# Will this change to a Trainium2 kernel pass its check?

The kernel runs 3 model parts in a row (granite350, mixerl, yuan) on the 8 cores of one Trainium2 chip. It is written with Tile and Bass and kept as a source tree under src/, which a build step joins into one file. The check builds it, runs it in the instruction-level simulator with the race detector on, and compares the outputs with a reference. The source before the change passes.

## The change

~~~diff
--- a/src/common/consts.py
+++ b/src/common/consts.py
@@ -11,27 +11,23 @@
         self.half = region("half", [128, 1], F32, 4)
         self.zeros = region("zeros", [128, 256], BF, 2)
         self.raw = region("raw", [32, 128], BF, 2)
-        self.gains = region("gains", [128, 32], BF, 2)
+        self.gains = [region(f"gains{i}", [128, 16], BF, 2) for i in range(2)]
         self.cols = region("cols", [128, 64], F32, 4)
         self.gain_parts, self.row_parts = [], []
     def gain(self, src, order):
         i = len(self.gain_parts)
-        self.gain_parts.append((self.gains[:, 8 * i : 8 * i + 8], src.rearrange(order, p=128, k=8 if "h" not in order else 4)))
+        self.gain_parts.append((self.gains[i // 2][:, 8 * (i % 2) : 8 * (i % 2) + 8], src.rearrange(order, p=128, k=8 if "h" not in order else 4)))
         return self.cols[:, 8 * i : 8 * i + 8]
     def turned(self, src):
         at, n = sum(b - a for a, b, _ in self.row_parts), src.shape[0] // 128
         self.row_parts.append((at, at + n, src))
         return self.cols[:, 32 + at : 32 + at + n]
-    def load_gains(self, S, eng, sem, a, b):
+    def gain_loads(self, a, b):
         for dst, src in self.gain_parts[a:b]:
-            if len(src.shape) == 3:
-                dst = dst.rearrange("p (h k) -> p h k", h=2)
-            eng.dma_start(out=dst, in_=src).then_inc(sem, 16)
-        return sem, S.loading(sem, self.gains, 16 * (b - a))
-    def load_rows(self, S, eng, sem):
+            yield dst.rearrange("p (h k) -> p h k", h=2) if len(src.shape) == 3 else dst, src
+    def row_loads(self):
         for a, b, src in self.row_parts:
-            eng.dma_start(out=self.raw[a:b, :], in_=src.rearrange("(k p) -> k p", p=128)).then_inc(sem, 16)
-        return sem, S.loading(sem, self.raw, 16 * len(self.row_parts))
+            yield self.raw[a:b, :], src.rearrange("(k p) -> k p", p=128)
     def build(self, S, nc, pid):
         p, g, big = S.pool, nc.gpsimd, self.big
         p.settle(g.memset(self.ident[:], 0.0))
@@ -56,9 +52,9 @@
         n = self.row_parts[-1][1]
         out = bank.bitcast(BF)[:, 0:n]
         S.dve.wait(S.pe, S.pe.mark(nc.tensor.transpose(out, self.raw[0:n, :], self.ident[0:n, 0:n])))
-        nc.vector.tensor_copy(self.cols[:, 16:32], self.gains[:, 16:32])
+        nc.vector.tensor_copy(self.cols[:, 16:32], self.gains[1][:])
         done = S.dve.settle(nc.vector.tensor_copy(self.cols[:, 32 : 32 + n], out))
         S.leave(S.pe, self.raw)
-        S.leave(S.dve, self.gains)
+        S.leave(S.dve, self.gains[1])
         return done
 
--- a/src/common/section.py
+++ b/src/common/section.py
@@ -17,7 +17,6 @@
         self.tc, self.name, self.done = tc, name, {}
         nc = tc.nc
         self.pe, self.act, self.dve, self.pool = (Line(e, s) for e, s in zip((nc.tensor, nc.scalar, nc.vector, nc.gpsimd), sems))
-        self.loads = {}
     def __enter__(self):
         self.body = self.tc.tile_critical(name=self.name, done=self.done)
         self.body.__enter__()
@@ -30,10 +29,6 @@
     def leave(self, line, *tensors):
         if line.n:
             self.done.setdefault((line.sem, line.n), []).extend(t[:] for t in tensors)
-    def loading(self, sem, tensor, count=16):
-        self.loads[sem] = self.loads.get(sem, 0) + count
-        self.done.setdefault((sem, self.loads[sem]), []).append(tensor[:])
-        return self.loads[sem]
 class Beats:
     def __init__(self, tc):
         self.tc, self.k = tc, 0
--- a/src/common/stream.py
+++ b/src/common/stream.py
@@ -3,32 +3,27 @@
 RINGS = 16
 class Stream:
     def __init__(self, arena, tc):
-        self.nc, self.arena, self.n = tc.nc, arena, 0
+        self.tc, self.nc, self.arena, self.n, self.batches = tc, tc.nc, arena, 0, 0
         self.sems = [tc.alloc_semaphore(f"ring{i}") for i in range(RINGS)]
-        self.plan, self.tiles, self.due = [], {}, {}
+        self.plan, self.tiles = [], {}
     def add(self, name, shape, parts):
         self.plan.append((name, shape, parts))
-    def issue(self, S, upto, credits=()):
-        credits = dict(credits)
-        while True:
+    def batch(self, *items, behind=()):
+        self.batches += 1
+        done = {}
+        with self.tc.tile_critical(name=f"stream{self.batches}", done=done):
+            if behind:
+                self.nc.sync.keepalive_nop([self.nc.sync.lower_ap(b[:]) for b in behind])
+            for item in items:
+                for eng, tile, sem, copies in self._upto(item) if isinstance(item, str) else [item]:
+                    for out, src in copies:
+                        eng.dma_start(out=out, in_=src).then_inc(sem, 16)
+                    done.setdefault((sem, 16 * len(copies)), []).append(tile[:])
+    def _upto(self, last):
+        name = None
+        while name != last:
             name, shape, parts = self.plan[self.n]
-            sem, slot = self.sems[self.n % RINGS], self.n % SLOTS
-            tile = self.arena.place(name, shape, BF, SLOT * slot)
-            if name in credits:
-                self.nc.sync.wait_ge(S.pe.sem, credits[name])
-            for src, part in parts:
-                self.nc.sync.dma_start(out=part(tile), in_=src).then_inc(sem, 16)
-            self.tiles[name] = tile
-            self.due[name] = (S, sem, S.loading(sem, tile, 16 * len(parts)))
+            tile = self.tiles[name] = self.arena.place(name, shape, BF, SLOT * (self.n % SLOTS))
+            yield self.nc.sync, tile, self.sems[self.n % RINGS], [(part(tile), src) for src, part in parts]
             self.n += 1
-            if name == upto:
-                return
-    def pause(self, *buffers):
-        self.nc.sync.keepalive_nop([self.nc.sync.lower_ap(b[:]) for b in buffers])
-    def need(self, S, line, name):
-        sect, sem, value = self.due[name]
-        if sect is S and line.met.get(sem, 0) < value:
-            line.eng.wait_ge(sem, value)
-            line.met[sem] = value
-        return self.tiles[name]
 
--- a/src/granite350/attention.py
+++ b/src/granite350/attention.py
@@ -9,14 +9,16 @@
 def run(S, nc, k):
     m, c, ar = k.g, k.consts, k.arena
     k.attn = st = State()
-    st.vx_ready = keys.values(S, nc, k)
     for q, mark in enumerate(keys.turn(S, nc, k, 0)):
         st.ready[q] = [mark]
+    rotated = query.rotate(S, nc, k, 1, S.pool, nc.gpsimd)
+    st.max_done[-2] = st.max_done[-1] = S.dve.n
     for t in scores.ORDER:
         scores.unit(S, nc, k, 0, t)
     for q, mark in enumerate(keys.turn(S, nc, k, 1)):
-        st.ready[2 + q] = [mark, query.turn(S, nc, k, 2 + q, (S.pe, 0))]
+        st.ready[2 + q] = [mark, query.turn(S, nc, k, 2 + q, rotated)]
         st.bank_free[q] = st.ready[2 + q][1]
+    st.vx_ready = keys.values(S, nc, k)
     scores.rows(S, nc, k, 0)
     for marks in st.ready.values():
         for mark in marks:
@@ -31,7 +33,8 @@
     flip(S, nc, k, 1)
     S.leave(S.pe, m.kall, m.kT, m.qT, m.mrow, m.vx, m.qr, m.mixN, c.ident, c.mask, c.maskT, *m.p)
     S.leave(S.act, m.kT, m.qT, *m.p)
-    S.leave(S.dve, m.kT, m.mrow, m.mixN, m.mixT, m.small)
+    S.leave(S.dve, m.kT, m.qT, m.mrow, m.mixN, m.mixT, m.small, m.rope_a, m.rope_b, k.cos, k.sin)
+    S.leave(S.pool, m.qr, m.rope_a, m.rope_b)
 def flip(S, nc, k, kp):
     m, c, st = k.g, k.consts, k.attn
     S.pe.wait(S.dve, st.max_done[15])
--- a/src/granite350/front.py
+++ b/src/granite350/front.py
@@ -4,12 +4,9 @@
 from src.common.types import ACT, ALU, BF
 from src.granite350 import config as C
 from src.granite350 import plan, rope
-def load(S, nc, k, *names):
-    tiles = {"x": k.g.x, "cos": k.cos, "sin": k.sin}
-    for name in names:
-        rows = k.w[name].rearrange("(j c i) d -> j c i d", c=8, i=C.OWN)[:, bass.ds(k.pid_sp, 1), :, :]
-        nc.sync.dma_start(out=tiles[name][:], in_=rows).then_inc(k.sems[name], 16)
-        k.loaded[name] = (k.sems[name], S.loading(k.sems[name], tiles[name]))
+def own_rows(k, name, tile):
+    rows = k.w[name].rearrange("(j c i) d -> j c i d", c=8, i=C.OWN)[:, bass.ds(k.pid_sp, 1), :, :]
+    return k.nc.sync, tile, k.sems[name], [(tile[:], rows)]
 def run(S, nc, k):
     m, c, ar = k.g, k.consts, k.arena
     ident, mask = c.build(S, nc, k.pid_pool)
@@ -20,16 +17,13 @@
     S.pe.wait(S.pool, ident)
     S.pe.wait(S.dve, zeros)
     warm.keep(S, nc, k, 5, 10)
-    nc.vector.wait_ge(*k.loaded["gains"])
-    S.dve.settle(nc.vector.tensor_copy(c.cols[:, 0:16], c.gains[:, 0:16]))
-    nc.scalar.wait_ge(*k.loaded["x"])
+    S.dve.settle(nc.vector.tensor_copy(c.cols[:, 0:16], c.gains[0][:]))
     ss = norms.square_sum(S, nc, m.junk0[:], m.x[:], k.ss1)
     S.pool.wait(S.act, ss)
     r1 = norms.rsqrt(S, nc, k.r1, k.ss1, 1 / C.DIM, C.EPS, c.half[:])
     S.pool.wait(S.pool, r1)
     S.pool.wait(S.dve, rest)
     S.pool.settle(nc.gpsimd.memset(m.kT[64:65], 1.0))
-    nc.tensor.wait_ge(*k.loaded["x"])
     flipped = []
     for h in range(2):
         out = ar.bank(h).bitcast(BF)
@@ -40,7 +34,7 @@
         flipped.append(S.dve.mark(nc.vector.tensor_tensor(m.hT[:, 4 * h : 4 * h + 4, :], src, gain, op=ALU.mult)))
     warm.keep(S, nc, k, 5, 8)
     c.turn_masks(S, nc, ar.bank(4), mask)
-    wkv = k.stream.need(S, S.pe, "wkv")
+    wkv = k.stream.tiles["wkv"]
     done = []
     for n in range(2):
         for h in range(2):
@@ -50,8 +44,6 @@
         done.append(t)
     S.dve.wait(S.pe, done[0])
     S.dve.wait(S.pool, r1)
-    nc.vector.wait_ge(*k.loaded["cos"])
-    nc.vector.wait_ge(*k.loaded["sin"])
     a, b = m.rope_a[:, 0:256], m.rope_b[:, 0:256]
     S.dve.settle(rope.products(nc, k, ar.bank(2)[:, 0:256], a, b))
     S.dve.mark(rope.combine(nc.vector, m.kr[:], a, b))
@@ -59,7 +51,7 @@
     S.act.wait(S.pool, r1)
     S.act.mark(nc.scalar.activation(m.v[:], ar.bank(3)[:, 0:256], ACT.Copy, scale=k.r1))
     S.leave(S.pe, m.x, m.hT, wkv, c.ident, c.maskT, c.zeros, *ar.pairs[0:3])
-    S.leave(S.dve, m.hT, m.kr, m.rope_a, m.rope_b, m.vx, m.qT, m.kT, m.small, c.cols, c.gains, c.mask, c.zeros, k.cos, k.sin, *ar.pairs[0:3])
+    S.leave(S.dve, m.hT, m.kr, m.rope_a, m.rope_b, m.vx, m.qT, m.kT, m.small, c.cols, c.gains[0], c.mask, c.zeros, k.cos, k.sin, *ar.pairs[0:3])
     S.leave(S.act, m.x, m.junk0, m.small, m.v, ar.pairs[1])
     S.leave(S.pool, c.ident, c.half, c.tri, c.maskT, m.kT, m.small)
 
--- a/src/granite350/mixout.py
+++ b/src/granite350/mixout.py
@@ -7,13 +7,13 @@
     done = []
     for n in range(2):
         for kp in range(2):
-            wo = k.stream.need(S, S.pe, f"w_o{kp}")
+            wo = k.stream.tiles[f"w_o{kp}"]
             for mark in st.mix_ready[kp]:
                 S.pe.wait(*mark)
             for g in range(4):
                 last = nc.tensor.matmul(ar.bank(4 + n), lhsT=m.mixT[:, kp, g, :], rhs=wo[:, g, 512 * n : 512 * n + 512], start=kp + g == 0, stop=kp == 1 and g == 3)
         done.append(S.pe.mark(last))
-    k.wo_done = done[1]
+    S.leave(S.pe, *[k.stream.tiles[f"w_o{n}"] for n in range(2)])
     rows, flips = [], []
     for n in range(2):
         half = slice(512 * n, 512 * n + 512)
@@ -40,7 +40,7 @@
     nc.gpsimd.tensor_copy(m.xo[:, 0:1024], m.xs[:])
     k.r2_ready = S.pool.settle(norms.power(S, nc, k.r2, k.ss2, 1 / C.DIM, C.EPS, c.half[:]))
     S.pool.mark(nc.gpsimd.tensor_copy(factors(m.xo), k.r2))
-    S.leave(S.pe, m.mixT, m.x1b, *[k.stream.tiles[f"w_o{n}"] for n in range(2)])
+    S.leave(S.pe, m.mixT, m.x1b)
     S.leave(S.dve, m.xs, m.x, m.x1, m.x1b, c.cols)
     S.leave(S.act, m.x1b, m.junk, m.mixT)
     S.leave(S.pool, m.xs, m.xo, m.small, c.half)
--- a/src/granite350/mlp.py
+++ b/src/granite350/mlp.py
@@ -15,22 +15,22 @@
 def carry(k):
     k.hid_ready = dict.fromkeys(k.hid_ready, 0)
     k.silu_done = dict.fromkeys(k.silu_done, 0)
-def hidden(S, nc, k, b, ready=(0, 0), fill=None):
+def hidden(S, nc, k, b, ready=(0, 0)):
     m = k.g
     rows, factor = ((m.xs, k.r2), (m.xr, factors(m.xr)))[b]
     for q, name in enumerate(("w_gate", "w_up")):
         marks = _products(S, nc, k, b, q, name, rows[:, 0:1024].rearrange("p (k t) -> p k t", k=8), ready)
-        k.gate_up_done[b, q] = S.pe.n
+        if b:
+            S.leave(S.pe, *[k.stream.tiles[f"{name}{h}"] for h in range(2)])
         for n in range(2):
             (_silu, _product)[q](S, nc, k, 2 * b + n, marks[n], factor)
         if (b, q) == (1, 0):
             flip(S, nc, k, 0)
             flip(S, nc, k, 1)
-            fill()
 def _products(S, nc, k, b, q, name, rows, ready):
     marks = []
     for h in range(2):
-        w = k.stream.need(S, S.pe, f"{name}{h}")
+        w = k.stream.tiles[f"{name}{h}"]
         S.pe.wait(S.dve, ready[h])
         for n in range(2):
             out = k.arena.bank(4 * b + 2 * q + n)
@@ -62,7 +62,7 @@
 def _down(S, nc, k, b, n):
     m = k.g
     for f in range(2):
-        w = k.stream.need(S, S.pe, f"w_down{f}")
+        w = k.stream.tiles[f"w_down{f}"]
         S.pe.wait(*k.hidT_ready[2 * b + f])
         pairs = [(m.hidT[:, 2 * b + f, i, :], w[:, i, 512 * n : 512 * n + 512]) for i in range(4)]
         mark = accumulate(S, nc, k.arena.bank(4 + 2 * b + n), pairs, first=f == 0, last=f == 1)
@@ -82,8 +82,7 @@
             S.act.mark(nc.scalar.activation(m.part[:, half], ar.bank(6 + n), ACT.Copy, scale=C.RESIDUAL))
         else:
             S.dve.mark(nc.vector.tensor_scalar(m.part[:, half], ar.bank(6 + n), C.RESIDUAL, None, op0=ALU.mult))
-    names = [f"{w}{h}" for w in ("w_gate", "w_up", "w_down") for h in range(2)]
-    S.leave(S.pe, m.xr, m.hidT, *m.hid, k.consts.ident, *[k.stream.tiles[n] for n in names], *ar.pairs)
+    S.leave(S.pe, m.xr, m.hidT, *m.hid, k.consts.ident, *[k.stream.tiles[f"w_down{h}"] for h in range(2)], *ar.pairs)
     S.leave(S.dve, m.xr, m.x1, m.hidT, m.part, *m.hid, *m.sg, *ar.pairs)
     S.leave(S.act, m.xr, m.hidT, m.part, *m.sg, *ar.pairs)
 def rest(S, nc, k):
--- a/src/granite350/query.py
+++ b/src/granite350/query.py
@@ -5,29 +5,28 @@
     m, ar = k.g, k.arena
     done = {}
     for h in range(2):
-        wq = k.stream.need(S, S.pe, f"w_q{h}")
+        wq = k.stream.tiles[f"w_q{h}"]
         for i in range(4):
             for n in range(2):
                 last = nc.tensor.matmul(ar.bank(n), lhsT=m.hT[:, 4 * h + i, :], rhs=wq[:, i, 512 * n : 512 * n + 512], start=h + i == 0, stop=h == 1 and i == 3)
                 if h == 1 and i == 3:
                     done[n] = S.pe.mark(last)
     warm.keep(S, nc, k, 5, 12)
-    for n in range(2):
-        half = slice(512 * n, 512 * n + 512)
-        a, b = m.rope_a[:, half], m.rope_b[:, half]
-        S.dve.wait(S.pe, done[n])
-        if n == 0:
-            S.dve.settle(rope.products(nc, k, ar.bank(n), a, b))
-            k.rotated = S.dve.mark(rope.combine(nc.vector, m.qr[:, half], a, b))
-            for kv in range(2):
-                turn(S, nc, k, kv, (S.dve, k.rotated))
-        else:
-            S.pool.wait(S.dve, S.dve.mark(rope.products(nc, k, ar.bank(n), a, b)))
-            S.pool.mark(rope.combine(nc.gpsimd, m.qr[:, half], a, b))
+    k.q_done = done
+    ready = rotate(S, nc, k, 0, S.dve, nc.vector)
+    for kv in range(2):
+        turn(S, nc, k, kv, ready)
     S.leave(S.pe, m.hT, m.qr, k.consts.ident, k.consts.zeros, ar.pairs[0], ar.pairs[2], ar.pairs[3], *[k.stream.tiles[f"w_q{n}"] for n in range(2)])
     S.leave(S.dve, m.rope_a, m.rope_b, m.qr, m.qT, m.small, k.cos, k.sin, ar.pairs[0], ar.pairs[3])
     S.leave(S.act, m.qT, ar.pairs[3])
-    S.leave(S.pool, m.qr, m.rope_a, m.rope_b)
+def rotate(S, nc, k, n, line, eng):
+    m = k.g
+    half = slice(512 * n, 512 * n + 512)
+    a, b = m.rope_a[:, half], m.rope_b[:, half]
+    if n == 0:
+        S.dve.wait(S.pe, k.q_done[0])
+    line.wait(S.dve, S.dve.mark(rope.products(nc, k, k.arena.bank(n), a, b)))
+    return line, line.mark(rope.combine(eng, m.qr[:, half], a, b))
 def turn(S, nc, k, kv, ready):
     m, c = k.g, k.consts
     line, copy = ((S.act, nc.scalar.copy), (S.dve, nc.vector.tensor_copy))[kv % 2]
--- a/src/mixerl/channels.py
+++ b/src/mixerl/channels.py
@@ -21,7 +21,7 @@
         k.hT_ready[j] = (line, line.mark(copy(m.hT[:, :, 128 * j : 128 * j + 128], out.rearrange("p (i t) -> p i t", i=8))))
 def up(S, nc, k, group):
     m, ar = k.m, k.arena
-    w = k.stream.need(S, S.pe, "m_up")
+    w = k.stream.tiles["m_up"]
     for j in group:
         S.pe.wait(*k.hT_ready[j])
     cols = slice(128 * group[0], 128 * group[-1] + 128)
@@ -33,7 +33,7 @@
         k.gelu_done.append(S.act.mark(nc.scalar.activation(m.gc[:, n, cols], out, ACT.Gelu_apprx_tanh, bias=m.b_up[:, n : n + 1])))
 def down(S, nc, k, group, part):
     m, ar = k.m, k.arena
-    w = k.stream.need(S, S.pe, "m_down")
+    w = k.stream.tiles["m_down"]
     for mark in k.gelu_done:
         S.pe.wait(S.act, mark)
     for mark in k.hT_ready.values():
--- a/src/mixerl/fold.py
+++ b/src/mixerl/fold.py
@@ -1,7 +1,7 @@
 from src.common.types import ALU
 def run(S, nc, k):
     m, ar = k.m, k.arena
-    w = k.stream.need(S, S.pe, "m_up")
+    w = k.stream.tiles["m_up"]
     bias = S.dve.mark(nc.vector.tensor_copy(k.b_c16[:], k.b_c))
     S.pe.wait(S.dve, bias)
     out = ar.bank(7)[:, 0:4]
--- a/src/mixerl/tokens.py
+++ b/src/mixerl/tokens.py
@@ -4,7 +4,7 @@
     for vec, op in ((k.g_t, ALU.mult), (k.b_t, ALU.add)):
         t = S.dve.settle(nc.vector.tensor_tensor(m.ht[:], m.ht[:], vec[:].unsqueeze(1).broadcast_to((128, 3, 128)), op=op))
     S.pe.wait(S.dve, t)
-    w = k.stream.need(S, S.pe, "m_tok")
+    w = k.stream.tiles["m_tok"]
     up, down = w[:, 0:1536].rearrange("p (k n) -> p k n", k=3), w[:, 1536:3072].rearrange("p (k n) -> p k n", k=4)
     gelu = []
     for n in range(4):
--- a/src/schedule.py
+++ b/src/schedule.py
@@ -11,8 +11,8 @@
 from src.granite350 import attention, front, mixout, mlp, query
 from src.granite350 import config as granite_config
 from src.granite350 import plan as granite_plan
-from src.mixerl import channels, fold, hand, output, tokens
-from src.mixerl import config as mixer_config
+from src.mixerl import channels, hand, output, tokens
+from src.mixerl import fold as mixer_fold
 from src.mixerl import plan as mixer_plan
 from src.yuan import fold as yuan_fold
 from src.yuan import hidden
@@ -21,7 +21,7 @@
 from src.yuan import plan as yuan_plan
 def setup(tc, ins, stack):
     nc = tc.nc
-    k = SimpleNamespace(loaded={}, gate_up_done={})
+    k = SimpleNamespace(nc=nc)
     k.arena = ar = Arena(nc, stack)
     k.w = {n.removeprefix("granite350_"): v for n, v in ins.items() if n.startswith("granite350_")}
     mw = {n.removeprefix("mixerl_"): v for n, v in ins.items() if n.startswith("mixerl_")}
@@ -33,7 +33,7 @@
     k.cos, k.sin = region("cos", [128, 32], BF, 2), region("sin", [128, 32], BF, 2)
     k.g_t, k.b_t, k.b_dn = (region(n, [128, 128], BF, 2) for n in ("g_t", "b_t", "b_dn"))
     k.b_c16 = region("b_c16", [128, 8], BF, 2)
-    k.rows = [(k.g_t, mw["g_t0"]), (k.b_t, mw["b_t0"]), (k.b_dn, mw["b_c0down"])]
+    k.rows = {"g_t": (k.g_t, mw["g_t0"]), "b_t": (k.b_t, mw["b_t0"]), "b_dn": (k.b_dn, mw["b_c0down"])}
     k.g_a, k.g_m = (c.gain(k.w[n], granite_plan.ORDER) for n in ("g_a", "g_m"))
     k.g_c, k.b_c = (c.gain(mw[n], "(p k) -> p k") for n in ("g_c0", "b_c0"))
     k.b_tu, k.b_td, k.b_up, k.g_y = (c.turned(v) for v in (mw["b_tu0"], mw["b_td0"], mw["b_c0up"], yw["g_m"]))
@@ -43,65 +43,61 @@
     mixer_plan.loads(k.stream, mw)
     yuan_plan.loads(k.stream, yw)
     k.beats = Beats(tc)
-    k.sems = {n: tc.alloc_semaphore(f"in_{n}") for n in ("x", "cos", "sin", "gains", "late", "rows", "own")}
+    k.sems = {n: tc.alloc_semaphore(f"in_{n}") for n in ("x", "cos", "sin", "gains", "late", "rows", *k.rows)}
     return k
 def run(tc, ins, outs):
     nc = tc.nc
     with ExitStack() as stack:
         k = setup(tc, ins, stack)
-        g, m, y, ar = k.g, k.m, k.y, k.arena
+        g, m, y, c = k.g, k.m, k.y, k.consts
         buffers = [g.kall, g.vall, g.xr, g.got, m.xt, m.ht, m.x2full, *m.got, *m.y1, *y.got, y.y0, *y.y2]
         stack.enter_context(tc.manual_schedule())
         ex = Exchange(tc, stack, buffers, 16)
+        gains = [(eng, c.gains[i], k.sems[n], list(c.gain_loads(2 * i, 2 * i + 2))) for i, (eng, n) in enumerate(((nc.scalar, "gains"), (nc.sync, "late")))]
+        rows = (nc.sync, c.raw, k.sems["rows"], list(c.row_loads()))
+        own = [(nc.sync, tile, k.sems[n], [(tile[:], src[:].unsqueeze(0).broadcast_to((128, 128)))]) for n, (tile, src) in k.rows.items()]
+        cos, sin = (front.own_rows(k, n, t) for n, t in (("cos", k.cos), ("sin", k.sin)))
+        k.stream.batch(gains[0], front.own_rows(k, "x", g.x), "wkv", cos, sin, "w_q1", gains[1], rows, *own)
         with k.beats.section("granite_front") as S:
-            k.loaded["gains"] = k.consts.load_gains(S, nc.scalar, k.sems["gains"], 0, 2)
-            front.load(S, nc, k, "x")
-            k.stream.issue(S, "wkv")
-            front.load(S, nc, k, "cos", "sin")
-            k.stream.issue(S, "w_q1")
-            late(S, nc, k)
             front.run(S, nc, k)
         ex.send(g.kall[:], g.kr[:], repeat="R (j i) f -> S (R i) j f", sizes={"i": 16})
         ex.send(g.vall[:], g.v[:], repeat="R (j i) f -> S (R i) j f", sizes={"i": 16})
         with k.beats.section("granite_query") as S:
             query.project(S, nc, k)
+        k.stream.batch("y_in1", behind=(g.kall, g.vall))
         with k.beats.section("granite_own") as S:
-            k.stream.pause(g.kall, g.vall)
-            k.stream.issue(S, "y_in1")
             attention.run(S, nc, k)
             mixout.run(S, nc, k)
-            k.stream.issue(S, "y_in3", {"y_in2": k.wo_done})
             mlp.own(S, nc, k)
         ex.pair(g.xr[:], g.xo[:])
+        k.stream.batch("y_in3")
+        fold(nc, k, 0, 2)
         with k.beats.section("granite_other") as S:
             mlp.carry(k)
-            S.act.wait(S.dve, k.consts.turn_rows(S, nc, ar.bank(3)))
-            yuan_fold.run(S, nc, k, range(0, 2))
-            mlp.hidden(S, nc, k, 1, fill=lambda: yuan_fold.run(S, nc, k, range(2, 4)))
-            k.stream.issue(S, "y_in7", {f"y_in{4 + i}": k.gate_up_done[1, i // 2] for i in range(4)})
+            mlp.hidden(S, nc, k, 1)
             mlp.down(S, nc, k)
         ex.pair(g.got[:], g.part[:])
+        k.stream.batch("y_in7")
         with k.beats.section("granite_rest") as S:
             mlp.rest(S, nc, k)
-        early = slice(0, granite_config.EARLY)
         with k.beats.section("granite_output") as S:
             mlp.output(S, nc, k)
+        early = slice(0, granite_config.EARLY)
         ex.send(m.xt[:], g.y0[early, :], rearrange="R (j i) (S f) -> S (R i) j f", sizes={"i": 16})
         with k.beats.section("mixer_hand") as S:
             hand.run(S, nc, k)
         ex.send(m.ht[:], m.hn[early, :], rearrange="R (j i) (S f) -> S (R i) j f", sizes={"i": 16})
         with k.beats.section("mixer_wait") as S:
             between(S, nc, k)
-            yuan_fold.run(S, nc, k, range(4, 6))
+        fold(nc, k, 2, 5)
         with k.beats.section("mixer_tokens") as S:
             tokens.run(S, nc, k)
         ex.send(m.x2full[:].rearrange("p c j f -> p c (j f)"), m.x2b[:].rearrange("p j f -> p (j f)"), repeat="R p f -> S p R f")
         with k.beats.section("mixer_fold") as S:
-            fold.run(S, nc, k)
-            yuan_fold.run(S, nc, k, range(6, 8))
+            mixer_fold.run(S, nc, k)
+        fold(nc, k, 5, 8)
+        k.stream.batch("y_down2", behind=(m.x2full,))
         with k.beats.section("mixer_channels0") as S:
-            k.stream.pause(m.x2full)
-            k.stream.issue(S, "y_down2")
             channels.first(S, nc, k)
         ex.send(flat(m.got[0]), flat(m.part[0], True), rearrange="R p (S f) -> S p R f")
         with k.beats.section("mixer_channels1") as S:
@@ -136,12 +132,9 @@
     S.pe.mark(nc.tensor.matmul(k.arena.bank(7)[:, 0:128], lhsT=c.ident[:], rhs=c.ident[:], start=True, stop=True))
     S.leave(S.pe, c.ident, c.zeros, k.arena.pairs[3])
     S.leave(S.pool, c.ident, c.ident32)
-def late(S, nc, k):
-    k.consts.load_gains(S, nc.sync, k.sems["late"], 2, 4)
-    k.consts.load_rows(S, nc.sync, k.sems["rows"])
-    for tile, src in k.rows:
-        nc.sync.dma_start(out=tile[:], in_=src[:].unsqueeze(0).broadcast_to((128, 128))).then_inc(k.sems["own"], 16)
-        S.loading(k.sems["own"], tile)
+def fold(nc, k, a, b):
+    with k.beats.section(f"yuan_fold{a}") as S:
+        yuan_fold.run(S, nc, k, range(a, b))
 def flat(tile, whole=False):
     return tile[:].rearrange("p c j f -> p (c j f)" if whole else "p c j f -> p c (j f)")
 def store(nc, k, outs):
--- a/src/yuan/fold.py
+++ b/src/yuan/fold.py
@@ -1,11 +1,10 @@
 from src.common.types import ACT, ALU
 def run(S, nc, k, blocks):
     for i in blocks:
-        w = k.stream.need(S, S.act, f"y_in{i}")
+        w = k.stream.tiles[f"y_in{i}"]
         second = w[:, 2:4, :].rearrange("p a n -> p (a n)")
         first = w[:, 0:2, :].rearrange("p a n -> p (a n)")
         t = S.act.mark(nc.scalar.activation(second, second, ACT.Copy, scale=k.g_y[:, 8 + i : 9 + i]))
-        k.stream.need(S, S.dve, f"y_in{i}")
         S.dve.wait(S.act, t)
         S.dve.mark(nc.vector.scalar_tensor_tensor(first, first, k.g_y[:, i : i + 1], second, op0=ALU.mult, op1=ALU.add))
         S.leave(S.act, w, k.consts.cols)
--- a/src/yuan/hidden.py
+++ b/src/yuan/hidden.py
@@ -4,7 +4,7 @@
 def run(S, nc, k):
     m, ar = k.y, k.arena
     k.hid_done = []
-    w = [k.stream.need(S, S.pe, f"y_in{i}") for i in range(8)]
+    w = [k.stream.tiles[f"y_in{i}"] for i in range(8)]
     for mark in k.yT_ready:
         S.pe.wait(*mark)
     for b, (a, n) in enumerate(C.HID):
@@ -31,7 +31,7 @@
         bank = ar.bank(4 * (1 - t) + q)
         pairs = []
         for b, (a, n) in enumerate(C.HID):
-            w = k.stream.need(S, S.pe, f"y_down{b // 2}")
+            w = k.stream.tiles[f"y_down{b // 2}"]
             if t == 0:
                 S.pe.wait(S.dve, k.hid_done[b])
             pairs.append((m.hid[0:n, b, 128 * t : 128 * t + 128], w[0:n, b % 2, 512 * q : 512 * q + 512]))
~~~

## Review

The change drops the line in granite_other of src/schedule.py that called turn_rows and shows no added call in its place. This grep asks where turn_rows, k.g_y, k.b_tu, k.b_td, k.b_up and the turned columns are called and read across src/.

~~~text
$ grep -rnE 'turn_rows|turned\(|g_y|b_tu|b_td|b_up|\.cols|gains|g_m\b|g_c\b|b_c\b' src
src/schedule.py:37:    k.g_a, k.g_m = (c.gain(k.w[n], granite_plan.ORDER) for n in ("g_a", "g_m"))
src/schedule.py:38:    k.g_c, k.b_c = (c.gain(mw[n], "(p k) -> p k") for n in ("g_c0", "b_c0"))
src/schedule.py:39:    k.b_tu, k.b_td, k.b_up, k.g_y = (c.turned(v) for v in (mw["b_tu0"], mw["b_td0"], mw["b_c0up"], yw["g_m"]))
src/schedule.py:46:    k.sems = {n: tc.alloc_semaphore(f"in_{n}") for n in ("x", "cos", "sin", "gains", "late", "rows", "own")}
src/schedule.py:57:            k.loaded["gains"] = k.consts.load_gains(S, nc.scalar, k.sems["gains"], 0, 2)
src/schedule.py:78:            S.act.wait(S.dve, k.consts.turn_rows(S, nc, ar.bank(3)))
src/schedule.py:140:    k.consts.load_gains(S, nc.sync, k.sems["late"], 2, 4)
src/common/consts.py:14:        self.gains = region("gains", [128, 32], BF, 2)
src/common/consts.py:15:        self.cols = region("cols", [128, 64], F32, 4)
src/common/consts.py:19:        self.gain_parts.append((self.gains[:, 8 * i : 8 * i + 8], src.rearrange(order, p=128, k=8 if "h" not in order else 4)))
src/common/consts.py:20:        return self.cols[:, 8 * i : 8 * i + 8]
src/common/consts.py:21:    def turned(self, src):
src/common/consts.py:24:        return self.cols[:, 32 + at : 32 + at + n]
src/common/consts.py:25:    def load_gains(self, S, eng, sem, a, b):
src/common/consts.py:30:        return sem, S.loading(sem, self.gains, 16 * (b - a))
src/common/consts.py:55:    def turn_rows(self, S, nc, bank):
src/common/consts.py:59:        nc.vector.tensor_copy(self.cols[:, 16:32], self.gains[:, 16:32])
src/common/consts.py:60:        done = S.dve.settle(nc.vector.tensor_copy(self.cols[:, 32 : 32 + n], out))
src/common/consts.py:62:        S.leave(S.dve, self.gains)
src/granite350/front.py:23:    nc.vector.wait_ge(*k.loaded["gains"])
src/granite350/front.py:24:    S.dve.settle(nc.vector.tensor_copy(c.cols[:, 0:16], c.gains[:, 0:16]))
src/granite350/front.py:62:    S.leave(S.dve, m.hT, m.kr, m.rope_a, m.rope_b, m.vx, m.qT, m.kT, m.small, c.cols, c.gains, c.mask, c.zeros, k.cos, k.sin, *ar.pairs[0:3])
src/granite350/mixout.py:29:        gain = k.g_m[:, 4 * n : 4 * n + 4].unsqueeze(2).broadcast_to((128, 4, 128))
src/granite350/mixout.py:44:    S.leave(S.dve, m.xs, m.x, m.x1, m.x1b, c.cols)
src/mixerl/tokens.py:15:        gelu.append(S.act.mark(nc.scalar.activation(m.gt[:, n, :], out, ACT.Gelu_apprx_tanh, bias=k.b_tu[:, n : n + 1])))
src/mixerl/tokens.py:25:        last = nc.vector.scalar_tensor_tensor(m.x2b[:, j, :], ar.bank(4 + j)[:, 0:128], k.b_td[:, j : j + 1], m.xt[:, j, :], op0=ALU.add, op1=ALU.add)
src/mixerl/tokens.py:29:        last = nc.vector.scalar_tensor_tensor(m.x2[:, j, :], ar.bank(4 + j)[:, 0:128], k.b_td[:, j : j + 1], m.xt[:, j, :], op0=ALU.add, op1=ALU.add)
src/mixerl/tokens.py:33:    S.leave(S.act, m.gt, k.consts.cols, *ar.pairs[0:2])
src/mixerl/tokens.py:34:    S.leave(S.dve, m.ht, m.xt, m.x2, k.consts.cols, k.g_t, k.b_t, k.b_dn, *ar.pairs[2:4])
src/mixerl/plan.py:20:        b_up=at("small2", "b_up", [128, 4], F32, 256),
src/mixerl/channels.py:33:        k.gelu_done.append(S.act.mark(nc.scalar.activation(m.gc[:, n, cols], out, ACT.Gelu_apprx_tanh, bias=m.b_up[:, n : n + 1])))
src/mixerl/channels.py:57:    S.leave(S.act, m.hT, m.gc, m.b_up, m.part[0], *ar.pairs)
src/mixerl/channels.py:67:    S.leave(S.act, m.gc, m.b_up, m.part[1], *ar.pairs[0:3])
src/mixerl/fold.py:5:    bias = S.dve.mark(nc.vector.tensor_copy(k.b_c16[:], k.b_c))
src/mixerl/fold.py:12:    nc.vector.tensor_tensor(m.b_up[:], out, k.b_up, op=ALU.add)
src/mixerl/fold.py:14:        last = nc.vector.tensor_scalar(w[:, i, :], w[:, i, :], k.g_c[:, i : i + 1], None, op0=ALU.mult)
src/mixerl/fold.py:17:    S.leave(S.dve, w, k.b_c16, m.b_up, k.consts.cols, ar.pairs[3])
src/yuan/fold.py:7:        t = S.act.mark(nc.scalar.activation(second, second, ACT.Copy, scale=k.g_y[:, 8 + i : 9 + i]))
src/yuan/fold.py:10:        S.dve.mark(nc.vector.scalar_tensor_tensor(first, first, k.g_y[:, i : i + 1], second, op0=ALU.mult, op1=ALU.add))
src/yuan/fold.py:11:        S.leave(S.act, w, k.consts.cols)
(41 lines in all)
~~~

The grep lists one caller of turn_rows, src/schedule.py line 78, which the change deletes; the columns of cols that turn_rows writes may lose their writer. What does the present run order in src/schedule.py show around that call? Bank 1 under rotate is a hazard to weigh too.

~~~text
$ cat -n src/schedule.py | sed -n '20,99p'
20	from src.yuan import output as yuan_output
21	from src.yuan import plan as yuan_plan
22	def setup(tc, ins, stack):
23	    nc = tc.nc
24	    k = SimpleNamespace(loaded={}, gate_up_done={})
25	    k.arena = ar = Arena(nc, stack)
26	    k.w = {n.removeprefix("granite350_"): v for n, v in ins.items() if n.startswith("granite350_")}
27	    mw = {n.removeprefix("mixerl_"): v for n, v in ins.items() if n.startswith("mixerl_")}
28	    yw = {n.removeprefix("yuan_"): v for n, v in ins.items() if n.startswith("yuan_")}
29	    k.pid_sp, k.pid_pool = nc.sync.partition_id(), nc.gpsimd.partition_id()
30	    k.g, k.m, k.y = granite_plan.tensors(ar), mixer_plan.tensors(ar), yuan_plan.tensors(ar)
31	    region = Region(ar, CONST, RECV)
32	    k.consts = c = Consts(region, granite_config.BIG)
33	    k.cos, k.sin = region("cos", [128, 32], BF, 2), region("sin", [128, 32], BF, 2)
34	    k.g_t, k.b_t, k.b_dn = (region(n, [128, 128], BF, 2) for n in ("g_t", "b_t", "b_dn"))
35	    k.b_c16 = region("b_c16", [128, 8], BF, 2)
36	    k.rows = [(k.g_t, mw["g_t0"]), (k.b_t, mw["b_t0"]), (k.b_dn, mw["b_c0down"])]
37	    k.g_a, k.g_m = (c.gain(k.w[n], granite_plan.ORDER) for n in ("g_a", "g_m"))
38	    k.g_c, k.b_c = (c.gain(mw[n], "(p k) -> p k") for n in ("g_c0", "b_c0"))
39	    k.b_tu, k.b_td, k.b_up, k.g_y = (c.turned(v) for v in (mw["b_tu0"], mw["b_td0"], mw["b_c0up"], yw["g_m"]))
40	    k.ss1, k.r1, k.ss2, k.r2 = (k.g.small[:, i : i + 1] for i in range(4))
41	    k.stream = Stream(ar, tc)
42	    granite_plan.loads(k.stream, k.w)
43	    mixer_plan.loads(k.stream, mw)
44	    yuan_plan.loads(k.stream, yw)
45	    k.beats = Beats(tc)
46	    k.sems = {n: tc.alloc_semaphore(f"in_{n}") for n in ("x", "cos", "sin", "gains", "late", "rows", "own")}
47	    return k
48	def run(tc, ins, outs):
49	    nc = tc.nc
50	    with ExitStack() as stack:
51	        k = setup(tc, ins, stack)
52	        g, m, y, ar = k.g, k.m, k.y, k.arena
53	        buffers = [g.kall, g.vall, g.xr, g.got, m.xt, m.ht, m.x2full, *m.got, *m.y1, *y.got, y.y0, *y.y2]
54	        stack.enter_context(tc.manual_schedule())
55	        ex = Exchange(tc, stack, buffers, 16)
56	        with k.beats.section("granite_front") as S:
57	            k.loaded["gains"] = k.consts.load_gains(S, nc.scalar, k.sems["gains"], 0, 2)
58	            front.load(S, nc, k, "x")
59	            k.stream.issue(S, "wkv")
60	            front.load(S, nc, k, "cos", "sin")
61	            k.stream.issue(S, "w_q1")
62	            late(S, nc, k)
63	            front.run(S, nc, k)
64	        ex.send(g.kall[:], g.kr[:], repeat="R (j i) f -> S (R i) j f", sizes={"i": 16})
65	        ex.send(g.vall[:], g.v[:], repeat="R (j i) f -> S (R i) j f", sizes={"i": 16})
66	        with k.beats.section("granite_query") as S:
67	            query.project(S, nc, k)
68	        with k.beats.section("granite_own") as S:
69	            k.stream.pause(g.kall, g.vall)
70	            k.stream.issue(S, "y_in1")
71	            attention.run(S, nc, k)
72	            mixout.run(S, nc, k)
73	            k.stream.issue(S, "y_in3", {"y_in2": k.wo_done})
74	            mlp.own(S, nc, k)
75	        ex.pair(g.xr[:], g.xo[:])
76	        with k.beats.section("granite_other") as S:
77	            mlp.carry(k)
78	            S.act.wait(S.dve, k.consts.turn_rows(S, nc, ar.bank(3)))
79	            yuan_fold.run(S, nc, k, range(0, 2))
80	            mlp.hidden(S, nc, k, 1, fill=lambda: yuan_fold.run(S, nc, k, range(2, 4)))
81	            k.stream.issue(S, "y_in7", {f"y_in{4 + i}": k.gate_up_done[1, i // 2] for i in range(4)})
82	            mlp.down(S, nc, k)
83	        ex.pair(g.got[:], g.part[:])
84	        with k.beats.section("granite_rest") as S:
85	            mlp.rest(S, nc, k)
86	        early = slice(0, granite_config.EARLY)
87	        with k.beats.section("granite_output") as S:
88	            mlp.output(S, nc, k)
89	        ex.send(m.xt[:], g.y0[early, :], rearrange="R (j i) (S f) -> S (R i) j f", sizes={"i": 16})
90	        with k.beats.section("mixer_hand") as S:
91	            hand.run(S, nc, k)
92	        ex.send(m.ht[:], m.hn[early, :], rearrange="R (j i) (S f) -> S (R i) j f", sizes={"i": 16})
93	        with k.beats.section("mixer_wait") as S:
94	            between(S, nc, k)
95	            yuan_fold.run(S, nc, k, range(4, 6))
96	        with k.beats.section("mixer_tokens") as S:
97	            tokens.run(S, nc, k)
98	        ex.send(m.x2full[:].rearrange("p c j f -> p c (j f)"), m.x2b[:].rearrange("p j f -> p (j f)"), repeat="R p f -> S p R f")
99	        with k.beats.section("mixer_fold") as S:
~~~

The fold at line 79 reads g_y from cols. Which regions does Consts set up, and what exactly do turn_rows and build write?

~~~text
$ cat -n src/common/consts.py | sed -n '1,64p'
1	import concourse.bass as bass
2	from src.common.types import ALU, BF, F32
3	class Consts:
4	    def __init__(self, region, big):
5	        self.big = big
6	        self.ident = region("ident", [128, 128], BF, 2)
7	        self.ident32 = region("ident32", [128, 128], F32, 4)
8	        self.tri = region("tri", [128, 128], BF, 2)
9	        self.maskT = region("maskT", [128, 2, 128], BF, 2)
10	        self.mask = region("mask", [128, 2, 128], BF, 2)
11	        self.half = region("half", [128, 1], F32, 4)
12	        self.zeros = region("zeros", [128, 256], BF, 2)
13	        self.raw = region("raw", [32, 128], BF, 2)
14	        self.gains = region("gains", [128, 32], BF, 2)
15	        self.cols = region("cols", [128, 64], F32, 4)
16	        self.gain_parts, self.row_parts = [], []
17	    def gain(self, src, order):
18	        i = len(self.gain_parts)
19	        self.gain_parts.append((self.gains[:, 8 * i : 8 * i + 8], src.rearrange(order, p=128, k=8 if "h" not in order else 4)))
20	        return self.cols[:, 8 * i : 8 * i + 8]
21	    def turned(self, src):
22	        at, n = sum(b - a for a, b, _ in self.row_parts), src.shape[0] // 128
23	        self.row_parts.append((at, at + n, src))
24	        return self.cols[:, 32 + at : 32 + at + n]
25	    def load_gains(self, S, eng, sem, a, b):
26	        for dst, src in self.gain_parts[a:b]:
27	            if len(src.shape) == 3:
28	                dst = dst.rearrange("p (h k) -> p h k", h=2)
29	            eng.dma_start(out=dst, in_=src).then_inc(sem, 16)
30	        return sem, S.loading(sem, self.gains, 16 * (b - a))
31	    def load_rows(self, S, eng, sem):
32	        for a, b, src in self.row_parts:
33	            eng.dma_start(out=self.raw[a:b, :], in_=src.rearrange("(k p) -> k p", p=128)).then_inc(sem, 16)
34	        return sem, S.loading(sem, self.raw, 16 * len(self.row_parts))
35	    def build(self, S, nc, pid):
36	        p, g, big = S.pool, nc.gpsimd, self.big
37	        p.settle(g.memset(self.ident[:], 0.0))
38	        ident = p.mark(g.affine_select(out=self.ident[:], in_=self.ident[:], compare_op=ALU.not_equal, fill=1.0, base=0, pattern=[[-1, 128]], channel_multiplier=1))
39	        g.memset(self.half[:], -0.5)
40	        g.memset(self.maskT[:, 0, :], 0.0)
41	        p.settle(g.memset(self.tri[:], 0.0))
42	        g.memset(self.maskT[:, 1, :], big)
43	        p.settle(g.affine_select(out=self.tri[:], in_=self.tri[:], compare_op=ALU.is_ge, fill=big, base=0, pattern=[[1, 128]], channel_multiplier=-1))
44	        own = self.tri[:, bass.ds(pid * 16, 16)].unsqueeze(1).broadcast_to((128, 4, 16))
45	        for b in range(2):
46	            mask = g.tensor_copy(self.maskT[:, b, 64 * b : 64 * b + 64].rearrange("p (g i) -> p g i", g=4), own)
47	        return ident, p.settle(mask)
48	    def turn_masks(self, S, nc, bank, mask):
49	        out = bank.bitcast(BF)[:, 0:256]
50	        S.pe.wait(S.pool, mask)
51	        for b in range(2):
52	            last = nc.tensor.transpose(out[:, 128 * b : 128 * b + 128], self.maskT[:, b, :], self.ident[:])
53	        S.dve.wait(S.pe, S.pe.mark(last))
54	        return S.dve.mark(nc.vector.tensor_copy(self.mask[:].rearrange("p b t -> p (b t)"), out))
55	    def turn_rows(self, S, nc, bank):
56	        n = self.row_parts[-1][1]
57	        out = bank.bitcast(BF)[:, 0:n]
58	        S.dve.wait(S.pe, S.pe.mark(nc.tensor.transpose(out, self.raw[0:n, :], self.ident[0:n, 0:n])))
59	        nc.vector.tensor_copy(self.cols[:, 16:32], self.gains[:, 16:32])
60	        done = S.dve.settle(nc.vector.tensor_copy(self.cols[:, 32 : 32 + n], out))
61	        S.leave(S.pe, self.raw)
62	        S.leave(S.dve, self.gains)
63	        return done
~~~

This read asks how a section records done marks, and how waits and settle work.

~~~text
$ cat -n src/common/section.py | sed -n '1,60p'
1	class Line:
2	    def __init__(self, eng, sem):
3	        self.eng, self.sem, self.n, self.met = eng, sem, 0, {}
4	    def mark(self, inst):
5	        inst.then_inc(self.sem, 1)
6	        self.n += 1
7	        return self.n
8	    def settle(self, inst):
9	        self.wait(self, self.mark(inst))
10	        return self.n
11	    def wait(self, line, n):
12	        if n > self.met.get(line, 0):
13	            self.eng.wait_ge(line.sem, n)
14	            self.met[line] = n
15	class Section:
16	    def __init__(self, tc, sems, name):
17	        self.tc, self.name, self.done = tc, name, {}
18	        nc = tc.nc
19	        self.pe, self.act, self.dve, self.pool = (Line(e, s) for e, s in zip((nc.tensor, nc.scalar, nc.vector, nc.gpsimd), sems))
20	        self.loads = {}
21	    def __enter__(self):
22	        self.body = self.tc.tile_critical(name=self.name, done=self.done)
23	        self.body.__enter__()
24	        return self
25	    def __exit__(self, *exc):
26	        for line in (self.pe, self.act, self.dve, self.pool):
27	            if line.n:
28	                self.done.setdefault((line.sem, line.n), [])
29	        return self.body.__exit__(*exc)
30	    def leave(self, line, *tensors):
31	        if line.n:
32	            self.done.setdefault((line.sem, line.n), []).extend(t[:] for t in tensors)
33	    def loading(self, sem, tensor, count=16):
34	        self.loads[sem] = self.loads.get(sem, 0) + count
35	        self.done.setdefault((sem, self.loads[sem]), []).append(tensor[:])
36	        return self.loads[sem]
37	class Beats:
38	    def __init__(self, tc):
39	        self.tc, self.k = tc, 0
40	        self.sets = [[tc.alloc_semaphore(f"{e}{i}") for e in ("pe", "act", "dve", "pool")] for i in range(2)]
41	    def section(self, name):
42	        self.k += 1
43	        return Section(self.tc, self.sets[self.k % 2], name)
~~~

The unwritten columns of cols weigh most so far. This grep asks how the libraries treat a read of SBUF that nothing wrote in the simulator.

~~~text
$ grep -rnE '(uninit|unwritten|never written|not written|before (it is |being )?written|no writer|undefined)' lib/concourse
(library or docs, not printed)
~~~

The library grep pointed to bass_interp_rust.pyi line 462. This read asks what the simulator does with a read of unwritten bytes, and whether that check is on by default.

~~~text
$ cat -n lib/concourse/bass_interp_rust.pyi | sed -n '440,475p'
(library or docs, not printed)
~~~

This read asks which steps of attention touch qr, qT and bank 1 around the moved rotate call.

~~~text
$ cat -n src/granite350/attention.py | sed -n '1,62p'
1	from src.common import transpose
2	from src.common.types import BF
3	from src.granite350 import keys, probs, query, scores
4	class State:
5	    def __init__(self):
6	        self.ready, self.vx_ready, self.packs = {}, 0, 0
7	        self.max_done, self.rows_done, self.exp_done, self.values_done = {}, {}, {}, {}
8	        self.normed, self.bank_free, self.mix_ready = {}, {}, {}
9	def run(S, nc, k):
10	    m, c, ar = k.g, k.consts, k.arena
11	    k.attn = st = State()
12	    st.vx_ready = keys.values(S, nc, k)
13	    for q, mark in enumerate(keys.turn(S, nc, k, 0)):
14	        st.ready[q] = [mark]
15	    for t in scores.ORDER:
16	        scores.unit(S, nc, k, 0, t)
17	    for q, mark in enumerate(keys.turn(S, nc, k, 1)):
18	        st.ready[2 + q] = [mark, query.turn(S, nc, k, 2 + q, (S.pe, 0))]
19	        st.bank_free[q] = st.ready[2 + q][1]
20	    scores.rows(S, nc, k, 0)
21	    for marks in st.ready.values():
22	        for mark in marks:
23	            S.pe.wait(*mark)
24	    for kv in range(4):
25	        between = [lambda: None] * (len(probs.PACKS) + 1)
26	        if kv < 3:
27	            between = [lambda t=t: scores.unit(S, nc, k, kv + 1, t) for t in scores.ORDER] + [lambda: None, lambda: scores.rows(S, nc, k, kv + 1)]
28	        else:
29	            between[1] = lambda: flip(S, nc, k, 0)
30	        probs.head(S, nc, k, kv, between)
31	    flip(S, nc, k, 1)
32	    S.leave(S.pe, m.kall, m.kT, m.qT, m.mrow, m.vx, m.qr, m.mixN, c.ident, c.mask, c.maskT, *m.p)
33	    S.leave(S.act, m.kT, m.qT, *m.p)
34	    S.leave(S.dve, m.kT, m.mrow, m.mixN, m.mixT, m.small)
35	def flip(S, nc, k, kp):
36	    m, c, st = k.g, k.consts, k.attn
37	    S.pe.wait(S.dve, st.max_done[15])
38	    S.pe.wait(S.dve, st.normed[2 * kp + 1])
39	    marks = []
40	    for half, (line, copy) in enumerate(((S.act, nc.scalar.copy), (S.dve, nc.vector.tensor_copy))):
41	        bank = k.arena.bank(2 * kp + half).bitcast(BF)
42	        srcs = [m.mixN[:, kp, t].rearrange("p a e -> p (a e)") for t in (2 * half, 2 * half + 1)]
43	        line.wait(S.pe, transpose.blocks(S, nc, c.ident, [bank[:, 0:128], bank[:, 128:256]], srcs))
44	        src = bank[:, 0:256].rearrange("p (j g i) -> p g j i", j=4, g=4)
45	        out = m.mixT[:, kp].rearrange("p g (j i) -> p g j i", j=8)[:, :, 4 * half : 4 * half + 4, :]
46	        marks.append((line, line.mark(copy(out, src))))
47	    st.mix_ready[kp] = marks
~~~

This listing of src/granite350/scores.py asks for its banks, marks, waits and bank_free or max_done handling, which decide the bank 1 hazard.

~~~text
$ grep -rnE . src/granite350/scores.py
1:from src.common.types import ALU, AX
2:ORDER = (3, 2, 1, 0)
3:def unit(S, nc, k, kv, t):
4:    m, c, st = k.g, k.consts, k.attn
5:    u, turn = 4 * kv + t, 4 * kv + ORDER.index(t)
6:    pair, n = k.arena.pairs[turn % 2], 256 * (t + 1)
7:    S.pe.wait(S.dve, st.max_done.get(turn - 2, 0))
8:    for mark in st.ready[kv]:
9:        S.pe.wait(*mark)
10:    lhsT = m.qT[:, kv, 2 * t : 2 * t + 2].rearrange("p j g i -> p (j g i)")
11:    keys = m.kT[:, kv].rearrange("p b t -> p (b t)")
12:    for a in range(0, n, 512):
13:        b = min(a + 512, n)
14:        nc.tensor.matmul(pair[:, a:b], lhsT=lhsT, rhs=keys[:, a:b], start=True, stop=b < n)
15:    diag = pair[:, 256 * t : n]
16:    last = nc.tensor.matmul(diag, lhsT=c.ident[:], rhs=c.mask[:].rearrange("p b t -> p (b t)"), start=False, stop=True)
17:    S.dve.wait(S.pe, S.pe.mark(last))
18:    inst = nc.vector.tensor_reduce(m.mrow[:, u : u + 1], pair[:, 0:n], axis=AX.X, op=ALU.max, negate=True)
19:    st.max_done[turn] = S.dve.mark(inst)
20:def rows(S, nc, k, kv):
21:    m, c, st = k.g, k.consts, k.attn
22:    out = k.arena.bank(6 + kv % 2)[0:1, :]
23:    S.pe.wait(*st.bank_free.get(kv, (S.dve, 0)))
24:    S.pe.wait(S.dve, st.max_done[4 * kv + 3])
25:    for t in range(4):
26:        u = 4 * kv + t
27:        last = nc.tensor.matmul(out[:, 128 * t : 128 * t + 128], lhsT=m.mrow[:, u : u + 1], rhs=c.ident[:], start=True, stop=True)
28:    S.act.wait(S.pe, S.pe.mark(last))
29:    st.rows_done[kv] = S.act.mark(nc.scalar.copy(m.qT[64:65, kv].rearrange("p j g i -> p (j g i)"), out))
~~~

This read asks how query.project and query.turn wait before the change, and which bank and engine each turn uses when called inside attention.

~~~text
$ cat -n src/granite350/query.py | sed -n '1,50p'
1	from src.common import transpose, warm
2	from src.common.types import BF
3	from src.granite350 import rope
4	def project(S, nc, k):
5	    m, ar = k.g, k.arena
6	    done = {}
7	    for h in range(2):
8	        wq = k.stream.need(S, S.pe, f"w_q{h}")
9	        for i in range(4):
10	            for n in range(2):
11	                last = nc.tensor.matmul(ar.bank(n), lhsT=m.hT[:, 4 * h + i, :], rhs=wq[:, i, 512 * n : 512 * n + 512], start=h + i == 0, stop=h == 1 and i == 3)
12	                if h == 1 and i == 3:
13	                    done[n] = S.pe.mark(last)
14	    warm.keep(S, nc, k, 5, 12)
15	    for n in range(2):
16	        half = slice(512 * n, 512 * n + 512)
17	        a, b = m.rope_a[:, half], m.rope_b[:, half]
18	        S.dve.wait(S.pe, done[n])
19	        if n == 0:
20	            S.dve.settle(rope.products(nc, k, ar.bank(n), a, b))
21	            k.rotated = S.dve.mark(rope.combine(nc.vector, m.qr[:, half], a, b))
22	            for kv in range(2):
23	                turn(S, nc, k, kv, (S.dve, k.rotated))
24	        else:
25	            S.pool.wait(S.dve, S.dve.mark(rope.products(nc, k, ar.bank(n), a, b)))
26	            S.pool.mark(rope.combine(nc.gpsimd, m.qr[:, half], a, b))
27	    S.leave(S.pe, m.hT, m.qr, k.consts.ident, k.consts.zeros, ar.pairs[0], ar.pairs[2], ar.pairs[3], *[k.stream.tiles[f"w_q{n}"] for n in range(2)])
28	    S.leave(S.dve, m.rope_a, m.rope_b, m.qr, m.qT, m.small, k.cos, k.sin, ar.pairs[0], ar.pairs[3])
29	    S.leave(S.act, m.qT, ar.pairs[3])
30	    S.leave(S.pool, m.qr, m.rope_a, m.rope_b)
31	def turn(S, nc, k, kv, ready):
32	    m, c = k.g, k.consts
33	    line, copy = ((S.act, nc.scalar.copy), (S.dve, nc.vector.tensor_copy))[kv % 2]
34	    bank = k.arena.bank(6 + kv % 2).bitcast(BF)
35	    S.pe.wait(*ready)
36	    srcs = [m.qr[:, 256 * kv + 64 * g : 256 * kv + 64 * g + 64] for g in range(4)]
37	    t = transpose.blocks(S, nc, c.ident, [bank[0:64, 128 * g : 128 * g + 128] for g in range(4)], srcs)
38	    line.wait(S.pe, t)
39	    src = bank[0:64, 0:512].rearrange("p (g j i) -> p g j i", g=4, i=16)
40	    return line, line.mark(copy(m.qT[0:64, kv].rearrange("p j g i -> p g j i"), src))
~~~

This grep asks whether the arena bytes of cols could count as written through another route: which lines of src/ write or name cols or raw by any other path, or switch the uninitialised read check off.

~~~text
$ grep -rnE 'self\.cols|c\.cols|consts\.cols|self\.raw|check_uninit|memset' src
src/common/consts.py:13:        self.raw = region("raw", [32, 128], BF, 2)
src/common/consts.py:15:        self.cols = region("cols", [128, 64], F32, 4)
src/common/consts.py:20:        return self.cols[:, 8 * i : 8 * i + 8]
src/common/consts.py:24:        return self.cols[:, 32 + at : 32 + at + n]
src/common/consts.py:33:            eng.dma_start(out=self.raw[a:b, :], in_=src.rearrange("(k p) -> k p", p=128)).then_inc(sem, 16)
src/common/consts.py:34:        return sem, S.loading(sem, self.raw, 16 * len(self.row_parts))
src/common/consts.py:37:        p.settle(g.memset(self.ident[:], 0.0))
src/common/consts.py:39:        g.memset(self.half[:], -0.5)
src/common/consts.py:40:        g.memset(self.maskT[:, 0, :], 0.0)
src/common/consts.py:41:        p.settle(g.memset(self.tri[:], 0.0))
src/common/consts.py:42:        g.memset(self.maskT[:, 1, :], big)
src/common/consts.py:58:        S.dve.wait(S.pe, S.pe.mark(nc.tensor.transpose(out, self.raw[0:n, :], self.ident[0:n, 0:n])))
src/common/consts.py:59:        nc.vector.tensor_copy(self.cols[:, 16:32], self.gains[:, 16:32])
src/common/consts.py:60:        done = S.dve.settle(nc.vector.tensor_copy(self.cols[:, 32 : 32 + n], out))
src/common/consts.py:61:        S.leave(S.pe, self.raw)
src/granite350/front.py:16:    zeros = S.dve.mark(nc.vector.memset(c.zeros[:], 0.0))
src/granite350/front.py:17:    nc.vector.memset(m.vx[:, :, :, 64:65], 1.0)
src/granite350/front.py:18:    nc.vector.memset(m.qT[64:128], 0.0)
src/granite350/front.py:19:    rest = S.dve.mark(nc.vector.memset(m.kT[64:128], 0.0))
src/granite350/front.py:24:    S.dve.settle(nc.vector.tensor_copy(c.cols[:, 0:16], c.gains[:, 0:16]))
src/granite350/front.py:31:    S.pool.settle(nc.gpsimd.memset(m.kT[64:65], 1.0))
src/granite350/front.py:62:    S.leave(S.dve, m.hT, m.kr, m.rope_a, m.rope_b, m.vx, m.qT, m.kT, m.small, c.cols, c.gains, c.mask, c.zeros, k.cos, k.sin, *ar.pairs[0:3])
src/granite350/mixout.py:44:    S.leave(S.dve, m.xs, m.x, m.x1, m.x1b, c.cols)
src/mixerl/tokens.py:33:    S.leave(S.act, m.gt, k.consts.cols, *ar.pairs[0:2])
src/mixerl/tokens.py:34:    S.leave(S.dve, m.ht, m.xt, m.x2, k.consts.cols, k.g_t, k.b_t, k.b_dn, *ar.pairs[2:4])
src/mixerl/fold.py:17:    S.leave(S.dve, w, k.b_c16, m.b_up, k.consts.cols, ar.pairs[3])
src/yuan/fold.py:11:        S.leave(S.act, w, k.consts.cols)
src/yuan/fold.py:12:        S.leave(S.dve, w, k.consts.cols)
~~~

The last grep shows no other route: writers of cols are front.py line 24 for columns 0 to 15 and consts.py lines 59 and 60 in turn_rows, and no line of src/ switches off the read check. How does the changed kernel end in the check?

## Verdict

1. The change moves loads into stream sections, folds into sections of their own, and half of the rope into granite_own. It deletes schedule.py line 78, the one call of turn_rows, and adds none.
2. consts.py lines 59-60, in turn_rows, write cols 16:32 and 32:32+n. The other writer, front.py line 24, fills 0:16. k.g_y is a turned slice above column 32 (consts.py line 24).
3. Before, ACT waited for turn_rows and then folded. Now yuan_fold0 comes first, and yuan/fold.py line 7 reads k.g_y as the ACT scale from unwritten SBUF. Tile has no write to wait for. The simulator's shadow memory raises on unwritten bytes by default (read in the library stub). This weighs most.
4. Bank 1: scores.unit line 7 waits for max_done -2 and -1, set after products. qr: PE waits for the Pool mark. The hazards on bank 1 and qr are closed.

Forecast: bad read.

## The check

~~~text
tile_stack_granite350_mixerl_yuan.py: 37 modules, 1220 lines
E   concourse.bass_interp.WorkerFailure: Worker process crashed during simulation: 1 (exit code 1), 2 (exit code 1), 3 (exit code 1), 4 (exit code 1), 5 (exit code 1), 6 (exit code 1), 7 (exit code 1), 8 (exit code 1)
E   Worker 1 raised RuntimeError: Attempt to read data for sbuf tensor timed_kernel/cols_188 (id: 97) accessed memory that's uninitialized [len(self.mem_ids) = 128]
E   caused by RuntimeError: in instruction I-1097: OpDebugInfo(OpDebugInfoData { op_name: None, tensorizer_id: None, filename: Some("tile_stack_granite350_mixerl_yuan.py"), lineno: Some(920), bass_funcname: Some("yuan_fold__run"), kernel_name: Some("test_tile_stack_granite350_mixerl_yuan:timed_kernel"), 
E   (The other workers' errors are in this exception's `raised`, and on stderr.)
1 failed
~~~

## Finding the cause

The run ended in a read of unwritten cols by yuan_fold, the expected bad read. A new place for the call of turn_rows is sought, with bank 3 as before and with later leaves of ident, cols and the pairs in the same section. Which lines of the changed source use bank 3 or pairs[1], and list the leaves in granite_own?

~~~text
$ grep -rnE 'turn_rows|attention\.run|ar\.bank\(3\)|arena\.bank\(|pairs\[1\]|\*ar\.pairs|c\.cols|max_done|pairs\[turn' src
src/schedule.py:69:            attention.run(S, nc, k)
src/schedule.py:132:    S.pe.mark(nc.tensor.matmul(k.arena.bank(7)[:, 0:128], lhsT=c.ident[:], rhs=c.ident[:], start=True, stop=True))
src/common/warm.py:3:        nc.tensor.matmul(k.arena.bank(bank)[:, 0:256], lhsT=k.consts.ident[:], rhs=k.consts.zeros[:], start=True, stop=True)
src/common/consts.py:51:    def turn_rows(self, S, nc, bank):
src/granite350/query.py:28:    line.wait(S.dve, S.dve.mark(rope.products(nc, k, k.arena.bank(n), a, b)))
src/granite350/query.py:33:    bank = k.arena.bank(6 + kv % 2).bitcast(BF)
src/granite350/probs.py:23:    bank = k.arena.bank(4 + q % 2)
src/granite350/probs.py:34:    return k.arena.bank(6 + kv % 2)[:, 0:260].rearrange("p (t e) -> p t e", t=4)
src/granite350/mlp.py:12:    S.leave(S.pe, m.xs, *[k.stream.tiles[f"{w}{h}"] for w in ("w_gate", "w_up") for h in range(2)], *ar.pairs)
src/granite350/mlp.py:13:    S.leave(S.dve, m.small, *m.hid, *m.sg, *ar.pairs)
src/granite350/mlp.py:14:    S.leave(S.act, m.small, *m.sg, *ar.pairs)
src/granite350/mlp.py:36:            out = k.arena.bank(4 * b + 2 * q + n)
src/granite350/mlp.py:43:    bank = k.arena.bank(4 * (f // 2) + f % 2)
src/granite350/mlp.py:50:    bank = k.arena.bank(4 * (f // 2) + 2 + f % 2)
src/granite350/mlp.py:54:    out = k.arena.bank(f).bitcast(BF)
src/granite350/mlp.py:68:        mark = accumulate(S, nc, k.arena.bank(4 + 2 * b + n), pairs, first=f == 0, last=f == 1)
src/granite350/mlp.py:85:    S.leave(S.pe, m.xr, m.hidT, *m.hid, k.consts.ident, *[k.stream.tiles[f"w_down{h}"] for h in range(2)], *ar.pairs)
src/granite350/mlp.py:86:    S.leave(S.dve, m.xr, m.x1, m.hidT, m.part, *m.hid, *m.sg, *ar.pairs)
src/granite350/mlp.py:87:    S.leave(S.act, m.xr, m.hidT, m.part, *m.sg, *ar.pairs)
src/granite350/front.py:20:    S.dve.settle(nc.vector.tensor_copy(c.cols[:, 0:16], c.gains[0][:]))
src/granite350/front.py:52:    S.act.mark(nc.scalar.activation(m.v[:], ar.bank(3)[:, 0:256], ACT.Copy, scale=k.r1))
src/granite350/front.py:53:    S.leave(S.pe, m.x, m.hT, wkv, c.ident, c.maskT, c.zeros, *ar.pairs[0:3])
src/granite350/front.py:54:    S.leave(S.dve, m.hT, m.kr, m.rope_a, m.rope_b, m.vx, m.qT, m.kT, m.small, c.cols, c.gains[0], c.mask, c.zeros, k.cos, k.sin, *ar.pairs[0:3])
src/granite350/front.py:55:    S.leave(S.act, m.x, m.junk0, m.small, m.v, ar.pairs[1])
src/granite350/mixout.py:44:    S.leave(S.dve, m.xs, m.x, m.x1, m.x1b, c.cols)
src/granite350/attention.py:7:        self.max_done, self.rows_done, self.exp_done, self.values_done = {}, {}, {}, {}
src/granite350/attention.py:15:    st.max_done[-2] = st.max_done[-1] = S.dve.n
src/granite350/attention.py:40:    S.pe.wait(S.dve, st.max_done[15])
src/granite350/attention.py:44:        bank = k.arena.bank(2 * kp + half).bitcast(BF)
src/granite350/scores.py:6:    pair, n = k.arena.pairs[turn % 2], 256 * (t + 1)
src/granite350/scores.py:7:    S.pe.wait(S.dve, st.max_done.get(turn - 2, 0))
src/granite350/scores.py:19:    st.max_done[turn] = S.dve.mark(inst)
src/granite350/scores.py:22:    out = k.arena.bank(6 + kv % 2)[0:1, :]
src/granite350/scores.py:24:    S.pe.wait(S.dve, st.max_done[4 * kv + 3])
src/granite350/keys.py:5:    bank = k.arena.bank(4 + kp).bitcast(BF)
src/mixerl/tokens.py:32:    S.leave(S.pe, w, m.ht, m.gt, *ar.pairs)
src/mixerl/tokens.py:33:    S.leave(S.act, m.gt, k.consts.cols, *ar.pairs[0:2])
src/mixerl/tokens.py:34:    S.leave(S.dve, m.ht, m.xt, m.x2, k.consts.cols, k.g_t, k.b_t, k.b_dn, *ar.pairs[2:4])
src/mixerl/channels.py:56:    S.leave(S.pe, m.hT, m.gc, c.ident, k.stream.tiles["m_up"], k.stream.tiles["m_down"], *ar.pairs, *m.hj)
src/mixerl/channels.py:57:    S.leave(S.act, m.hT, m.gc, m.b_up, m.part[0], *ar.pairs)
(45 lines in all)
~~~

This read asks what the changed attention.run does first, and whether anything writes pair 1 before the max_done entries set ahead of the score units.

~~~text
$ cat -n src/granite350/attention.py | sed -n '9,37p'
9	def run(S, nc, k):
10	    m, c, ar = k.g, k.consts, k.arena
11	    k.attn = st = State()
12	    for q, mark in enumerate(keys.turn(S, nc, k, 0)):
13	        st.ready[q] = [mark]
14	    rotated = query.rotate(S, nc, k, 1, S.pool, nc.gpsimd)
15	    st.max_done[-2] = st.max_done[-1] = S.dve.n
16	    for t in scores.ORDER:
17	        scores.unit(S, nc, k, 0, t)
18	    for q, mark in enumerate(keys.turn(S, nc, k, 1)):
19	        st.ready[2 + q] = [mark, query.turn(S, nc, k, 2 + q, rotated)]
20	        st.bank_free[q] = st.ready[2 + q][1]
21	    st.vx_ready = keys.values(S, nc, k)
22	    scores.rows(S, nc, k, 0)
23	    for marks in st.ready.values():
24	        for mark in marks:
25	            S.pe.wait(*mark)
26	    for kv in range(4):
27	        between = [lambda: None] * (len(probs.PACKS) + 1)
28	        if kv < 3:
29	            between = [lambda t=t: scores.unit(S, nc, k, kv + 1, t) for t in scores.ORDER] + [lambda: None, lambda: scores.rows(S, nc, k, kv + 1)]
30	        else:
31	            between[1] = lambda: flip(S, nc, k, 0)
32	        probs.head(S, nc, k, kv, between)
33	    flip(S, nc, k, 1)
34	    S.leave(S.pe, m.kall, m.kT, m.qT, m.mrow, m.vx, m.qr, m.mixN, c.ident, c.mask, c.maskT, *m.p)
35	    S.leave(S.act, m.kT, m.qT, *m.p)
36	    S.leave(S.dve, m.kT, m.qT, m.mrow, m.mixN, m.mixT, m.small, m.rope_a, m.rope_b, k.cos, k.sin)
37	    S.leave(S.pool, m.qr, m.rope_a, m.rope_b)
~~~

This look asks what check.log says of kept drains or left-out tensors, since the batches behind kall, vall and x2full read these without listing them.

~~~text
$ grep -rnE '[Ww]arn|drain|left out|leaves out|keeps' check.log
1:WARNING: tile_critical section (traced at src/common/stream.py:14) still waits and drains, because done= leaves out timed_kernel/g_kall_131, timed_kernel/g_vall_132
2:WARNING: tile_critical section (traced at src/common/stream.py:14) still waits and drains, because done= leaves out timed_kernel/m_x2full_150
180:WARNING  concourse:_compat.py:1116 tile_critical section (traced at src/common/stream.py:14) still waits and drains, because done= leaves out timed_kernel/g_kall_131, timed_kernel/g_vall_132
181:WARNING  concourse:_compat.py:1116 tile_critical section (traced at src/common/stream.py:14) still waits and drains, because done= leaves out timed_kernel/m_x2full_150
~~~

The lists show bank 3, in pair 1, guarded by max_done[-1], set from S.dve.n at attention.py line 15 ahead of the scores; ident, cols and the pairs are left later in granite_own. The log names two kept drains, only as warnings. Does calling turn_rows ahead of attention.run, on k.arena.bank(3), clear the unwritten read of cols?

The message names a read of uninitialized bytes of cols by an instruction of yuan_fold.run. Line 7 of src/yuan/fold.py scales by k.g_y, a turned column slice above column 32 of cols. These columns are written by turn_rows in src/common/consts.py. The change removed its one call, which stood ahead of the folds in granite_other, when the folds moved to sections of their own; front.py line 20 fills columns 0 to 15 only. The first of the fold sections, yuan_fold0, so reads columns without a writer. A call at the head of granite_own precedes every fold. Bank 3 is guarded there: scores.unit line 7 waits for max_done[-1], which holds the DVE count after turn_rows. That section later leaves c.ident, c.cols and the pairs.

~~~diff
--- a/src/schedule.py
+++ b/src/schedule.py
@@ -66,6 +66,7 @@
             query.project(S, nc, k)
         k.stream.batch("y_in1", behind=(g.kall, g.vall))
         with k.beats.section("granite_own") as S:
+            c.turn_rows(S, nc, k.arena.bank(3))
             attention.run(S, nc, k)
             mixout.run(S, nc, k)
             mlp.own(S, nc, k)
~~~

The folds likely find the columns in use written, since Tile has a listed DVE value in granite_own for cols to wait on. The kernel likely passes, with the two drain warnings about kall, vall and x2full unchanged in the log.

~~~text
tile_stack_granite350_mixerl_yuan.py: 37 modules, 1221 lines
Relative error of output 0 in the simulator: 1.540e-03
Relative error of output 1 in the simulator: 3.783e-03
Relative error of output 2 in the simulator: 4.885e-03
1 passed
~~~

## Why

The change deleted the one call of turn_rows, in granite_other of src/schedule.py, when it moved the folds into sections of their own. turn_rows in src/common/consts.py writes columns of cols from 16 on, while src/granite350/front.py fills columns 0 to 15. Line 7 of src/yuan/fold.py scales by k.g_y, a slice of cols above column 32, so the fold read columns that nothing had written. The run stopped on an uninitialized read of cols in yuan_fold__run. One added line, calling turn_rows on k.arena.bank(3) ahead of attention.run in granite_own, made the kernel pass, with the rest of the change kept. In these runs the folds held where turn_rows was called ahead of them, in granite_other before the change and in granite_own in the version that passed, and failed where no call was left.

Read before the verdict: src/schedule.py:20-99, src/common/consts.py:1-64, src/common/section.py:1-60, lib/concourse/bass_interp_rust.pyi:440-475, src/granite350/attention.py:1-62, src/granite350/query.py:1-50.
